# Will this change to a Trainium2 kernel pass its check?

The kernel runs 4 model parts in a row (aimv2, gmlpb, mamba370, rnnt) on the 8 cores of one Trainium2 chip. It is written with Tile and Bass and kept as a source tree under src/, which a build step joins into one file. The check builds it, runs it in the instruction-level simulator with the race detector on, and compares the outputs with a reference. The source before the change passes.

## The change

~~~diff
--- a/src/aimv2/dense.py
+++ b/src/aimv2/dense.py
@@ -9,7 +9,7 @@
 from src.gmlpb.loads import constants
 from src.mamba370 import weights
 EARLY = 4
-ISSUE = {1: "down01", 2: "win1", 4: "win2", 5: "down10"}
+ISSUE = {1: "win2", 2: "wout1"}
 def dense(k):
     nc = k.nc
     with section(k, "aimv2_dense"):
@@ -20,14 +20,14 @@
                 offset.row_sum(k, sums, 4 * h + c)
             k.stream.release(f"wp{h}", *sums.at[f"WS{4 * h + 3}"])
         diagonal = offset.diagonal(k, sums)
-        k.stream.issue("wzv")
+        k.stream.issue("down00")
         rows = constants(k, k.io[0])
         own.last_sums()
         own.sums(0)
         own.last_root()
         c = own.sums(1)
         k.pe.hold(nc.sync, c)
-        k.stream.issue("wpg")
+        k.stream.issue("down02")
         ready = [own.last_turn(k.bank[6])]
         own.root()
         for lane, c in ready:
@@ -35,15 +35,12 @@
         gate_up.ahead(k, 0, (k.bank[0], k.bank[1]))
         ready += own.turn((k.bank[7], k.bank[6]))
         gate_up.ahead(k, 1, (k.bank[2], k.bank[3]))
-        k.stream.take(nc.vector)
         nc.scalar.preload_act_table_set(SILU)
         def behind(g):
             if g in ISSUE:
                 k.stream.issue(ISSUE[g])
             if g == 1:
-                weights.halves(k)
-            if 2 <= g <= 4:
-                weights.fold(k, g - 2)
+                weights.half_taps(k)
         ready = gate_up.gate_up(k, ready, behind)
         nc.scalar.preload_act_table_set(LN_EXP)
         k.act(nc.scalar.activation(k["hf"][:], k["spread"][:, vectors.A_LOG], ACT.Exp))
@@ -79,7 +76,7 @@
         pairs = (k.bank[6], k.bank[4]), seconds[0:2]
         sums = gate_up.later(k, 0, pairs[0])
         k.pe.hold(nc.sync, sums[1])
-        k.stream.issue("wout1")
+        k.stream.issue("down10")
         gelued = list(dense_in.gelu_first(k, counts, banks))
         k.act.hold(nc.tensor, done[1])
         gate_up.later(k, 1, pairs[1], 0, EARLY)
--- a/src/common/vectors.py
+++ b/src/common/vectors.py
@@ -17,7 +17,7 @@
     "prow": (RECV + 8704, [128, 768], BF16),
     "hf": (CONST + 4352, [128, 4], F32),
     "h0": (CONST + 1664, [SEQ, 512], BF16),
-    "ghalf": (CONST + 4640, [128, 4], F32),
+    "arrived": (CONST + 4640, [1, 4], F32),
 }
 def column(k, name, n):
     return k["cols"][:, FIRST[name]:FIRST[name] + n]
--- a/src/gmlpb/dense_out.py
+++ b/src/gmlpb/dense_out.py
@@ -1,9 +1,10 @@
 from src.aimv2 import gate_up
-from src.aimv2.down import first_part, rest_out, rest_sums
+from src.aimv2.down import first_part
 from src.common.dims import ABC, ALU, LN_EXP
-from src.common.pe import Feed, warm
+from src.common.pe import warm
 from src.common.section import behind, finished, section
-from src.gmlpb.spatial import FIRST, LOADED
+from src.gmlpb.spatial import FIRST
+from src.mamba370 import weights
 from src.mamba370.own import norm_in, turned
 from src.rnnt import drive, loop
 def dense_out(k):
@@ -12,6 +13,7 @@
         nc.scalar.preload_act_table_set(LN_EXP)
         prod, y, out = k["prod"], k["y1"], k.bank[4]
         u, row = k["uT"], slice(96, 97)
+        gains = weights.gains(k)
         k.stream.ready(nc.tensor, "wout0", "wout1")
         nc.tensor.matmul(out[0:ABC, :], k["ones"][row, 0:ABC], k["brow"][row, 0:512], start=True, stop=False)
         for g in range(3):
@@ -22,6 +24,10 @@
                 for i in range(2):
                     half = slice(64 * i, 64 * i + 64)
                     dve.hold(nc.tensor, dve(nc.vector.tensor_tensor(prod[half, tiles], k["recv3_1"][half].rearrange("p (j i) t -> p i j t", i=2)[:, i], u[half, tiles], ALU.mult)))
+            if g == 0:
+                dve.hold(nc.sync)
+                k.stream.issue("wzv")
+                k.stream.take(nc.vector)
             for t in range(4 * g, 4 * g + 4):
                 mm = nc.tensor.matmul(out[0:ABC, :], prod[:, t, :], k[f"wout{t // 6}"][:, t % 6, :], start=False, stop=t == 11)
         c = pe(mm)
@@ -38,18 +44,31 @@
         finished(k, "y1T", (k.act, copied))
         multiplied = gate_up.later_mul(k, 1, (k.bank[5], k.bank[7]))
         finished(k, "hid", (dve, multiplied))
+        k.pool.hold(nc.tensor, gains)
+        vector, scalar = (nc.vector, dve), (nc.scalar, k.act)
+        folded = weights.fold(k, "pg", (k.bank[2], k.bank[4]), (scalar, vector))
+        dve.hold(nc.tensor, sent)
+        folded.append(weights.fold_dt(k, k.bank[0], *scalar))
+        k.stream.release("wpg", pe, pe.n)
+        dve.hold(nc.tensor, multiplied)
+        folded += weights.fold(k, "val", (k.bank[5], k.bank[7]), (scalar, vector))
         dve.hold(nc.vector, multiplied)
         first_part(k, k.bank[FIRST], summed)
+        for lane, c in folded[0:2]:
+            lane.hold(nc.tensor, c)
+        folded += weights.fold(k, "z", (k.bank[2], k.bank[4]), (scalar, scalar))
+        k.stream.release("wzv", pe, pe.n)
+        finished(k, "gdiag", (pe, pe.n))
+        finished(k, "wf", *folded)
         loop.first(k, k.bank[3])
         drive.bias_columns(k)
-        dve.hold(nc.tensor, multiplied)
-        rest = Feed(rest_sums(k, k.bank[2], 0, LOADED))
-        rest.drain()
         summed = pe.n
-        last = warm(k, k.bank[4], 1)
+        k.act.hold(nc.tensor, copied)
+        last = warm(k, k.bank[1], 1)
         k.pool(nc.gpsimd.memset(k["pre"][:, :, 0:4], 0.0))
-        rest_out(k, k.bank[2], summed, "x1_1")
-        finished(k, [f"bank{b}" for b in (0, 1, 2, 3, 5, FIRST, 7)], (pe, summed), (dve, dve.n), (k.act, copied))
-        finished(k, "bank4", (pe, last))
+        for b, at in zip((2, 4, 0, 5, 7, 2, 4), folded, strict=True):
+            finished(k, f"bank{b}", (pe, summed), at)
+        finished(k, ["bank3", "bank6"], (pe, summed), (dve, dve.n))
+        finished(k, "bank1", (pe, last), (k.act, copied))
         behind(k)
 
--- a/src/mamba370/loads.py
+++ b/src/mamba370/loads.py
@@ -10,6 +10,6 @@
     return lambda k: [(ALL, k.ins["mamba370_w_o"][1024 * h:1024 * h + 1024, 0:512].rearrange("(k p) n -> p k n", p=128))]
 def _own(k):
     return [(ALL, k.ins["mamba370_w_o"][bass.ds(k.core * 256, 256), 512:1024].rearrange("(f p) n -> p f n", p=128))]
-W_IN = [("wzv", [128, 2, 8, 256], _zv), ("wpg", [128, 8, 260], _pg), ("wf", [128, 4, 772], None)]
+W_IN = [("wpg", [128, 8, 260], _pg), ("wzv", [128, 2, 8, 256], _zv), ("wf", [128, 4, 772], None)]
 W_OUT = [*[(f"mwo{h}", [128, 8, 512], _out(h)) for h in range(2)], ("mwos", [128, 2, 512], _own)]
 
--- a/src/mamba370/plan.py
+++ b/src/mamba370/plan.py
@@ -3,6 +3,7 @@
 from src.common.dims import AB, BF16, CORES, F32
 from src.mamba370.config import DIM, T
 PLAN = {
+    "gdiag": (W + 59136, [128, 8, 128], BF16),
     "dtap": (W + 41856, [128, 16, 128], BF16),
     "dskip": (W + 45952, [128, 2, 128], BF16),
     "hn": (W + 16896, [AB, 512], BF16),
--- a/src/mamba370/sequence.py
+++ b/src/mamba370/sequence.py
@@ -109,7 +109,7 @@
             part.out(t, *(act if t % 2 else dve))
         k.pe.hold(nc.sync, opened)
         k.stream.issue("rin1")
-        left.take(6)
+        left.take(7)
         finished(k, ["bank3", "bank4", "bank6"], (k.pe, opened))
         finished(k, "bank0", (k.pe, k.pe.n))
         for t, b in enumerate((5, 1, 2, 7)):
--- a/src/mamba370/weights.py
+++ b/src/mamba370/weights.py
@@ -1,22 +1,37 @@
 from src.common.dims import ALU
 from src.common.vectors import SKIP, column
-def halves(k):
+PARTS = {"z": 0, "val": 256, "pg": 512}
+def half_taps(k):
     taps = column(k, "taps", 16)
     k.dve.hold(k.nc.vector)
     k.dve(k.nc.vector.tensor_scalar(taps, taps, 0.5, None, ALU.mult))
-    k.dve(k.nc.vector.tensor_scalar(k["ghalf"][:], column(k, "mamba370_g_a", 8)[:, 4:8], 0.5, None, ALU.mult))
-def fold(k, part):
-    nc, dve, wf, cols = k.nc, k.dve, k["wf"], column(k, "mamba370_g_a", 8)
-    name, src, n = ("wpg", k["wpg"], 260) if part == 2 else ("wzv", k["wzv"][:, part], 256)
-    k.stream.ready(nc.vector, name)
-    lo, g, half = 256 * part, k["ghalf"][:] if part == 0 else cols[:, 4:8], (0.5, ALU.mult) if part == 0 else (None,)
+def gains(k):
+    shape, g = [128, 8, 128], column(k, "mamba370_g_a", 8)
+    return k.pool(k.nc.gpsimd.tensor_tensor(k["gdiag"][:], k["ident"][:].unsqueeze(1).to_broadcast(shape), g.unsqueeze(2).to_broadcast(shape), ALU.mult))
+def _source(k, part):
+    return ("wpg", k["wpg"]) if part == "pg" else ("wzv", k["wzv"][:, part == "val"])
+def _copy(k, out, src, engine, lane, scale):
+    if engine is k.nc.scalar:
+        return lane, lane(engine.mul(out, src, scale))
+    return lane, lane(engine.tensor_scalar(out, src, scale, None, ALU.mult))
+def fold(k, part, banks, engines):
+    nc, out, lo = k.nc, [], PARTS[part]
+    name, src = _source(k, part)
+    k.stream.ready(nc.tensor, name)
+    for n, (bank, at) in enumerate(zip(banks, engines, strict=True)):
+        for i in range(2):
+            for half in (2 * n + i, 2 * n + i + 4):
+                last = nc.tensor.matmul(bank[:, 256 * i:256 * i + 256], k["gdiag"][:, half, :], src[:, half, 0:256], start=half < 4, stop=half >= 4)
+        k.pe.hold(at[0], k.pe(last))
+        out.append(_copy(k, k["wf"][:, 2 * n:2 * n + 2, lo:lo + 256], bank[:].rearrange("p (i f) -> p i f", i=2), *at, 0.5 if part == "z" else 1.0))
+    return out
+def fold_dt(k, bank, engine, lane):
+    nc = k.nc
     for kt in range(4):
-        last = nc.vector.tensor_scalar(wf[:, kt, lo:lo + n], src[:, kt, 0:n], cols[:, kt:kt + 1], half[0], ALU.mult, *half[1:])
-    dve(last)
-    dve.hold(nc.vector)
-    for kt in range(4):
-        last = nc.vector.scalar_tensor_tensor(wf[:, kt, lo:lo + n], src[:, kt + 4, 0:n], g[:, kt:kt + 1], wf[:, kt, lo:lo + n], ALU.mult, ALU.add)
-    k.stream.release(name, dve, dve(last), last=part > 0)
+        for half in (kt, kt + 4):
+            last = nc.tensor.matmul(bank[:, 4 * kt:4 * kt + 4], k["gdiag"][:, half, :], k["wpg"][:, half, 256:260], start=half < 4, stop=half >= 4)
+    k.pe.hold(engine, k.pe(last))
+    return _copy(k, k["wf"][:, :, 768:772], bank[:, 0:16].rearrange("p (t h) -> p t h", t=4), engine, lane, 1.0)
 def tap_diagonals(k):
     nc = k.nc
     for j in range(16):
--- a/src/rnnt/last.py
+++ b/src/rnnt/last.py
@@ -2,16 +2,15 @@
 from src.common.dims import LN_EXP, SIGMOID
 from src.common.pe import Feed
 from src.common.section import behind, finished, section
-from src.gmlpb.spatial import LOADED
 from src.mamba370 import own
 from src.rnnt import drive, loop, mlp
 LOADS = {0: "rup0", 2: "rup1", 3: "rdn0", 5: "rdn1"}
-FIRST = (2, 1, 0, 0, 0, 0, 0, 0, 0, 0)
-REST = (0, 0, 1, 1, 1, 0, 1, 1, 1, 1)
+FIRST = (1, 1, 0, 0, 0, 0, 0, 0, 0, 0)
+REST = (1, 1, 1, 1, 1, 1, 1, 1, 1, 2)
 def last(k):
     nc = k.nc
     with section(k, "last"):
-        rest = Feed(rest_sums(k, k.bank[5], LOADED, 22))
+        rest = Feed(rest_sums(k, k.bank[5], 0, 22))
         padded = k.pool(nc.gpsimd.memset(k["trC"][:], 0.0))
         gained = own.gained(k)
         product = Feed(own.w_out(k, gained, k.bank[2]))
--- a/src/schedule.py
+++ b/src/schedule.py
@@ -10,17 +10,17 @@
 from src.mamba370.sequence import sequence
 from src.rnnt.last import last
 from src.rnnt import loads as rnnt_loads
-LOADS = [*gmlpb_loads.POSITION, *aimv2_loads.FIRST, *mamba_loads.W_IN, *aimv2_loads.DOWN[0],
-         *gmlpb_loads.W_IN, gmlpb_loads.W_OUT[0], aimv2_loads.DOWN[1][0], gmlpb_loads.W_OUT[1], aimv2_loads.DOWN[1][1], mamba_loads.W_OUT[2], aimv2_loads.DOWN[1][2],
+LOADS = [*gmlpb_loads.POSITION, *aimv2_loads.FIRST, *aimv2_loads.DOWN[0], *gmlpb_loads.W_IN, *gmlpb_loads.W_OUT, aimv2_loads.DOWN[1][0],
+         *mamba_loads.W_IN, aimv2_loads.DOWN[1][1], mamba_loads.W_OUT[2], aimv2_loads.DOWN[1][2],
          *mamba_loads.W_OUT[:2], *rnnt_loads.GATES[2:], *rnnt_loads.GATES[:2], *rnnt_loads.DENSE]
 SLOT = [*range(14), 1,
         0, 2, 3,
-        4, 5, 6,
-        7, 0, 2, 14,
-        8, 10, 9,
-        0, 11, 13, 12,
-        2, 7, 1, 14,
-        10, 3, 13, 12, 0]
+        4, 5, 6, 14, 7,
+        8, 9, 4, 5,
+        6, 10, 11,
+        12, 13,
+        1, 7, 14, 9,
+        10, 5, 13, 12, 4]
 def run(k):
     attention(k)
     turn = "R e S t -> S e R t"
@@ -31,11 +31,11 @@
     exchange.send(k, *[(k[f"recv3_{q}"][:], k[f"send3_{q}"][:], "R f S t -> S f R t") for q in range(2)])
     dense_out(k)
     exchange.send(k, (k["recv4"][:], k["send4"][:], "R p q l -> S p R q l"))
-    arrived = k.nc.gpsimd.tensor_copy(k["ghalf"][0:1, 0:1], k["recv4"][0:1, 0, 0, 0:1])
+    arrived = k.nc.gpsimd.tensor_copy(k["arrived"][0:1, 0:1], k["recv4"][0:1, 0, 0, 0:1])
     early = outputs.gather_early(k, arrived)
     sequence(k)
     exchange.send(k, *[(k[f"recv5_{f}"][:], k[f"send5_{f}"][:], "R p S l -> S p R l") for f in range(2)])
-    arrived = k.nc.gpsimd.tensor_copy(k["ghalf"][0:1, 1:2], k["recv5_1"][0:1, 0, 0:1])
+    arrived = k.nc.gpsimd.tensor_copy(k["arrived"][0:1, 1:2], k["recv5_1"][0:1, 0, 0:1])
     with k.tc.issue_after(arrived.ins):
         exchange.send(k, *[(k[f"recvb_{i}"][:], k[f"sendb_{i}"][:], "R p S q l -> S p R q l") for i in range(2)])
     outputs.store_early(k, *early)
~~~

## Review

The diff rewrites the load order LOADS and the slot list SLOT in src/schedule.py and moves several stream.issue calls. This look reads src/schedule.py whole: which slots do the loads take, and in what order do the sections run?

~~~text
$ cat -n src/schedule.py | sed -n '1,60p'
1	from src.aimv2 import loads as aimv2_loads
2	from src.aimv2.attention import attention
3	from src.aimv2.dense import dense
4	from src.common import exchange, outputs
5	from src.gmlpb import loads as gmlpb_loads
6	from src.gmlpb.config import RUN
7	from src.gmlpb.dense_out import dense_out
8	from src.gmlpb.spatial import spatial
9	from src.mamba370 import loads as mamba_loads
10	from src.mamba370.sequence import sequence
11	from src.rnnt.last import last
12	from src.rnnt import loads as rnnt_loads
13	LOADS = [*gmlpb_loads.POSITION, *aimv2_loads.FIRST, *mamba_loads.W_IN, *aimv2_loads.DOWN[0],
14	         *gmlpb_loads.W_IN, gmlpb_loads.W_OUT[0], aimv2_loads.DOWN[1][0], gmlpb_loads.W_OUT[1], aimv2_loads.DOWN[1][1], mamba_loads.W_OUT[2], aimv2_loads.DOWN[1][2],
15	         *mamba_loads.W_OUT[:2], *rnnt_loads.GATES[2:], *rnnt_loads.GATES[:2], *rnnt_loads.DENSE]
16	SLOT = [*range(14), 1,
17	        0, 2, 3,
18	        4, 5, 6,
19	        7, 0, 2, 14,
20	        8, 10, 9,
21	        0, 11, 13, 12,
22	        2, 7, 1, 14,
23	        10, 3, 13, 12, 0]
24	def run(k):
25	    attention(k)
26	    turn = "R e S t -> S e R t"
27	    exchange.send(k, (k["recv1a"][:], k["send1a"][:], turn), (k["recv1b"][:], k["send1b"][:], turn))
28	    dense(k)
29	    exchange.send(k, (k["recv2"][:], k["gvn"][:].rearrange("p (s f) -> p s f", s=8), f"R (t q) S f -> S (R t) q f;t={RUN}"))
30	    spatial(k)
31	    exchange.send(k, *[(k[f"recv3_{q}"][:], k[f"send3_{q}"][:], "R f S t -> S f R t") for q in range(2)])
32	    dense_out(k)
33	    exchange.send(k, (k["recv4"][:], k["send4"][:], "R p q l -> S p R q l"))
34	    arrived = k.nc.gpsimd.tensor_copy(k["ghalf"][0:1, 0:1], k["recv4"][0:1, 0, 0, 0:1])
35	    early = outputs.gather_early(k, arrived)
36	    sequence(k)
37	    exchange.send(k, *[(k[f"recv5_{f}"][:], k[f"send5_{f}"][:], "R p S l -> S p R l") for f in range(2)])
38	    arrived = k.nc.gpsimd.tensor_copy(k["ghalf"][0:1, 1:2], k["recv5_1"][0:1, 0, 0:1])
39	    with k.tc.issue_after(arrived.ins):
40	        exchange.send(k, *[(k[f"recvb_{i}"][:], k[f"sendb_{i}"][:], "R p S q l -> S p R q l") for i in range(2)])
41	    outputs.store_early(k, *early)
42	    last(k)
43	    outputs.late(k, arrived)
~~~

The diff moves stream.issue, stream.take, stream.ready and stream.release calls. This look greps these names in all of src/: where is each load issued, awaited and released, and where is the stream class defined?

~~~text
$ grep -rnE 'stream\.|class Stream|left\.take|first_part|rest_sums|rest_out|LOADED' src
src/aimv2/down.py:10:        k.stream.ready(nc.tensor, f"down{n}{f // 8}")
src/aimv2/down.py:18:def first_part(k, bank, count):
src/aimv2/down.py:28:def rest_sums(k, bank, lo, hi):
src/aimv2/down.py:32:            k.stream.ready(nc.tensor, f"down{n}{f // 8}")
src/aimv2/down.py:41:            k.stream.release(f"down{n}{j}", k.pe, k.pe.n)
src/aimv2/down.py:42:def rest_out(k, bank, count, name):
src/aimv2/project.py:12:            k.stream.ready(nc.tensor, f"wo{h // 4}")
src/aimv2/project.py:28:                k.stream.release(f"wo{j}", k.pe, c)
src/aimv2/dense.py:21:            k.stream.release(f"wp{h}", *sums.at[f"WS{4 * h + 3}"])
src/aimv2/dense.py:23:        k.stream.issue("wzv")
src/aimv2/dense.py:30:        k.stream.issue("wpg")
src/aimv2/dense.py:38:        k.stream.take(nc.vector)
src/aimv2/dense.py:42:                k.stream.issue(ISSUE[g])
src/aimv2/dense.py:82:        k.stream.issue("wout1")
src/aimv2/attention.py:60:        k.stream.issue("wo0")
src/aimv2/attention.py:62:        k.stream.issue("up2")
src/aimv2/attention.py:104:        k.stream.issue("gate3")
src/aimv2/gate_up.py:20:            k.stream.ready(k.nc.tensor, name)
src/aimv2/gate_up.py:28:                k.stream.release(f"{m}{f // 4}", k.pe, k.pe.n)
src/aimv2/gate_up.py:30:                k.stream.release("gu5", k.pe, k.pe.n)
src/common/section.py:6:    k.stream.restart()
src/common/stream.py:4:class Stream:
src/gmlpb/dense_in.py:31:        k.stream.ready(nc.tensor, name)
src/gmlpb/dense_in.py:53:            k.stream.ready(nc.tensor, *[name for name, *_ in pieces])
src/gmlpb/dense_in.py:61:        k.stream.release(f"win{j}", pe, pe.n)
src/gmlpb/dense_out.py:2:from src.aimv2.down import first_part, rest_out, rest_sums
src/gmlpb/dense_out.py:6:from src.gmlpb.spatial import FIRST, LOADED
src/gmlpb/dense_out.py:15:        k.stream.ready(nc.tensor, "wout0", "wout1")
src/gmlpb/dense_out.py:29:            k.stream.release(f"wout{h}", pe, c)
src/gmlpb/dense_out.py:42:        first_part(k, k.bank[FIRST], summed)
src/gmlpb/dense_out.py:46:        rest = Feed(rest_sums(k, k.bank[2], 0, LOADED))
src/gmlpb/dense_out.py:51:        rest_out(k, k.bank[2], summed, "x1_1")
src/gmlpb/offset.py:6:    k.stream.ready(nc.scalar, name)
src/gmlpb/position.py:7:        k.stream.ready(g, name)
src/gmlpb/spatial.py:10:LOADED = 8
src/gmlpb/spatial.py:32:        k.first = Feed(first_pieces(k, 1, k.bank[FIRST], 0, LOADED))
src/mamba370/partial.py:13:        k.stream.ready(g, "mwos")
src/mamba370/sequence.py:6:from src.gmlpb.spatial import LOADED
src/mamba370/sequence.py:22:        k.stream.issue("rin0")
src/mamba370/sequence.py:74:        k.stream.release("wf", k.pe, k.pe.n)
(73 lines in all)
~~~

The grep put the Stream class in src/common/stream.py line 4, and src/schedule.py lines 13 to 23 gave the old load and slot lists. This look asks how ready, release, issue, take and restart count semaphores and how a reused slot waits for its previous tenant.

~~~text
$ cat -n src/common/stream.py | sed -n '1,80p'
1	from src.common.arena import RING, SLOT, SLOTS
2	from src.common.lanes import Lane
3	from src.common.section import finished
4	class Stream:
5	    def __init__(self, k, loads, slots):
6	        self.k, self.loads, self.next = k, loads, 0
7	        self.lane = [Lane(k.tc, f"slot{s}") for s in range(SLOTS + 1)]
8	        self.slot = {load[0]: s for load, s in zip(loads, slots, strict=True)}
9	        self.holder, self.freed = {}, set()
10	        self.credit, self.arrival = {}, {}
11	        k.lanes += self.lane
12	        k.loose |= set(self.lane)
13	    def restart(self):
14	        self.credit, self.arrival = {}, {}
15	    def take(self, engine):
16	        name, shape, _ = self.loads[self.next]
17	        s = self.slot[name]
18	        old = self.holder.get(s)
19	        assert old is None or old in self.freed, f"{name} would overwrite {old}, which is still in use"
20	        for lane, count in self.credit.pop(s, ()):
21	            lane.hold(engine, count)
22	        self.holder[s] = name
23	        self.next += 1
24	        return self.k.place(name, RING + SLOT * s, shape)
25	    def issue(self, upto):
26	        k = self.k
27	        while upto not in self.holder.values() or self.holder[self.slot[upto]] != upto:
28	            name, _, parts = self.loads[self.next]
29	            t, lane = self.take(k.nc.sync), self.lane[self.slot[name]]
30	            for where, src in parts(k):
31	                lane.dma(k.nc.sync.dma_start(out=t[where], in_=src))
32	            self.arrival[name] = lane.n
33	            finished(k, name, (lane, lane.n))
34	    def ready(self, engine, *names):
35	        for name in names:
36	            if name in self.arrival:
37	                self.lane[self.slot[name]].hold(engine, self.arrival[name])
38	    def release(self, name, lane, count, last=True, also=()):
39	        s = self.slot[name]
40	        arrived = [(self.lane[s], self.arrival[name])] if name in self.arrival else []
41	        finished(self.k, name, *arrived, (lane, count), *also)
42	        if last:
43	            self.credit[s] = ((lane, count), *also)
44	            self.freed.add(name)
~~~

The diff drops rest_sums and rest_out from dense_out and starts rest_sums in src/rnnt/last.py at 0. This look reads src/aimv2/down.py, where the grep found first_part and rest_sums: which pieces run when, and when are the down loads released?

~~~text
$ cat -n src/aimv2/down.py | sed -n '1,60p'
1	from src.common.dims import ABC, ALU, D
2	from src.common.pe import Feed
3	from src.common.section import finished
4	TILES = 22
5	def first_pieces(k, n, bank, lo=0, hi=TILES, cols=slice(0, 512), late=(TILES, 0)):
6	    nc = k.nc
7	    for f in range(lo, hi):
8	        if f == late[0]:
9	            k.dve.hold(nc.tensor, late[1])
10	        k.stream.ready(nc.tensor, f"down{n}{f // 8}")
11	        last = nc.tensor.matmul(bank[0:ABC, cols], k["hid"][:, f, 0:ABC], k[f"down{n}{f // 8}"][:, f % 8, cols], start=f == lo, stop=f == hi - 1)
12	        if f == hi - 1:
13	            k.pe(last)
14	        yield
15	def first_sums(k, *args, **kwargs):
16	    Feed(first_pieces(k, *args, **kwargs)).drain()
17	    return k.pe.n
18	def first_part(k, bank, count):
19	    k.pe.hold(k.nc.vector, count)
20	    finished(k, ["x1_0", "x1p"], (k.dve, k.dve(k.nc.vector.tensor_tensor(k["x1p"][:], bank[0:ABC, :], k["x1_0"][:, 512:1024], ALU.add))))
21	def first_out(k, n, bank, cols=slice(0, 512), count=None):
22	    k.pe.hold(k.nc.vector, count)
23	    place = slice(512 * n + cols.start, 512 * n + cols.stop)
24	    x = k["x1p"][:, cols] if n else k["x1_0"][:, place]
25	    c = k.dve(k.nc.vector.tensor_tensor(k["y0_0"][:, place], bank[0:ABC, cols], x, ALU.add))
26	    finished(k, "y0_0", (k.dve, c))
27	    return c
28	def rest_sums(k, bank, lo, hi):
29	    nc = k.nc
30	    for f in range(lo, hi):
31	        for n in range(2):
32	            k.stream.ready(nc.tensor, f"down{n}{f // 8}")
33	            last = nc.tensor.matmul(bank[D * n:D * n + D, :], k["hid"][:, f, ABC:ABC + D], k[f"down{n}{f // 8}"][:, f % 8, :], start=f == lo, stop=f == hi - 1)
34	        if f == hi - 1:
35	            k.pe(last)
36	        if f % 2:
37	            yield
38	def release(k, *pieces):
39	    for j in pieces:
40	        for n in range(2):
41	            k.stream.release(f"down{n}{j}", k.pe, k.pe.n)
42	def rest_out(k, bank, count, name):
43	    k.pe.hold(k.nc.vector, count)
44	    finished(k, name, (k.dve, k.dve(k.nc.vector.tensor_tensor(k[name][:], bank[:], k["x1_1"][:], ALU.add))))
~~~

The diff removes the import of LOADED from src/gmlpb/spatial.py, whose lines 10 and 32 the grep printed. This look asks what LOADED and FIRST bound, and which down weights the spatial section reads before the new issue points.

~~~text
$ cat -n src/gmlpb/spatial.py | sed -n '1,80p'
1	from src.aimv2 import gate_up
2	from src.aimv2.dense import EARLY
3	from src.aimv2.down import first_pieces
4	from src.common.dims import ALU
5	from src.common.pe import Feed
6	from src.common.section import behind, finished, section
7	from src.gmlpb.config import RUNS, parts
8	BANKS = (0, 3, 1, 2)
9	FIRST = 6
10	LOADED = 8
11	def spatial(k):
12	    nc, pe = k.nc, k.pe
13	    with section(k, "gmlpb_spatial"):
14	        recv, wposT = k["recv2"], k["wposT"]
15	        copied = []
16	        for q in range(2):
17	            for th in range(2):
18	                ps = k.bank[BANKS[2 * q + th]]
19	                for r in range(RUNS):
20	                    for rows, cols in parts(q):
21	                        mm = nc.tensor.matmul(ps[rows, 0:384], recv[:, r, cols], wposT[:, r, 384 * th:384 * th + 384], start=r == 0, stop=r == RUNS - 1)
22	                pe.hold(nc.vector, pe(mm))
23	                out, off = (t.rearrange("p (c t) -> p c t", c=4) for t in (ps[:, 0:384], k["goff"][:, q, 384 * th:384 * th + 384]))
24	                copied.append((k.dve, k.dve(nc.vector.scalar_tensor_tensor(k[f"send3_{q}"][:, 4 * th:4 * th + 4, :], out, k["ucols"][:, 12 + q:13 + q], off, ALU.mult, ALU.add))))
25	        for q in range(2):
26	            finished(k, f"send3_{q}", copied[2 * q + 1])
27	        for b, c in zip(BANKS, copied):
28	            finished(k, f"bank{b}", c)
29	        pair = (k.bank[5], k.bank[7])
30	        sums = gate_up.later(k, 1, pair, EARLY)
31	        gate_up.later_tanh(k, 1, pair[0], sums[0])
32	        k.first = Feed(first_pieces(k, 1, k.bank[FIRST], 0, LOADED))
33	        k.first.take(3)
34	        finished(k, f"bank{FIRST}", (pe, sums[1]))
35	        behind(k)
~~~

The changed hunks of src/gmlpb/dense_out.py print only parts of the section. This look reads the old file whole: which engines touch banks 0 to 7 before the new folds, and what do the names sent, copied, summed and multiplied hold?

~~~text
$ cat -n src/gmlpb/dense_out.py | sed -n '1,60p'
1	from src.aimv2 import gate_up
2	from src.aimv2.down import first_part, rest_out, rest_sums
3	from src.common.dims import ABC, ALU, LN_EXP
4	from src.common.pe import Feed, warm
5	from src.common.section import behind, finished, section
6	from src.gmlpb.spatial import FIRST, LOADED
7	from src.mamba370.own import norm_in, turned
8	from src.rnnt import drive, loop
9	def dense_out(k):
10	    nc, pe, dve = k.nc, k.pe, k.dve
11	    with section(k, "gmlpb_out"):
12	        nc.scalar.preload_act_table_set(LN_EXP)
13	        prod, y, out = k["prod"], k["y1"], k.bank[4]
14	        u, row = k["uT"], slice(96, 97)
15	        k.stream.ready(nc.tensor, "wout0", "wout1")
16	        nc.tensor.matmul(out[0:ABC, :], k["ones"][row, 0:ABC], k["brow"][row, 0:512], start=True, stop=False)
17	        for g in range(3):
18	            tiles = slice(4 * g, 4 * g + 4)
19	            if g < 2:
20	                dve.hold(nc.tensor, dve(nc.vector.tensor_tensor(prod[:, tiles], k["recv3_0"][:, tiles], u[:, tiles], ALU.mult)))
21	            else:
22	                for i in range(2):
23	                    half = slice(64 * i, 64 * i + 64)
24	                    dve.hold(nc.tensor, dve(nc.vector.tensor_tensor(prod[half, tiles], k["recv3_1"][half].rearrange("p (j i) t -> p i j t", i=2)[:, i], u[half, tiles], ALU.mult)))
25	            for t in range(4 * g, 4 * g + 4):
26	                mm = nc.tensor.matmul(out[0:ABC, :], prod[:, t, :], k[f"wout{t // 6}"][:, t % 6, :], start=False, stop=t == 11)
27	        c = pe(mm)
28	        for h in range(2):
29	            k.stream.release(f"wout{h}", pe, c)
30	        pe.hold(nc.vector, c)
31	        added = dve(nc.vector.tensor_tensor(y[:], out[0:ABC, :], k["y0_0"][:, 0:512], ALU.add))
32	        finished(k, "y1", (dve, added))
33	        k.first.drain()
34	        summed = pe.n
35	        sent = norm_in(k, added, k.bank[0])
36	        finished(k, "send4", (dve, sent))
37	        copied = turned(k, added, k.bank[1])
38	        finished(k, "y1T", (k.act, copied))
39	        multiplied = gate_up.later_mul(k, 1, (k.bank[5], k.bank[7]))
40	        finished(k, "hid", (dve, multiplied))
41	        dve.hold(nc.vector, multiplied)
42	        first_part(k, k.bank[FIRST], summed)
43	        loop.first(k, k.bank[3])
44	        drive.bias_columns(k)
45	        dve.hold(nc.tensor, multiplied)
46	        rest = Feed(rest_sums(k, k.bank[2], 0, LOADED))
47	        rest.drain()
48	        summed = pe.n
49	        last = warm(k, k.bank[4], 1)
50	        k.pool(nc.gpsimd.memset(k["pre"][:, :, 0:4], 0.0))
51	        rest_out(k, k.bank[2], summed, "x1_1")
52	        finished(k, [f"bank{b}" for b in (0, 1, 2, 3, 5, FIRST, 7)], (pe, summed), (dve, dve.n), (k.act, copied))
53	        finished(k, "bank4", (pe, last))
54	        behind(k)
~~~

The slot credit and arrival records in src/common/stream.py are dropped by restart, and down.py lines 30 to 37 run f from lo to hi and yield after odd f. How does src/common/section.py, which the stream imports, order tiles and banks across sections once restart has cleared them?

~~~text
$ cat -n src/common/section.py | sed -n '1,60p'
1	from contextlib import contextmanager
2	@contextmanager
3	def section(k, name):
4	    for lane in k.lanes:
5	        lane.restart()
6	    k.stream.restart()
7	    k.used, k.early, done = {}, {}, {}
8	    with k.tc.tile_critical(name=name, done=done):
9	        yield
10	        ends = [(lane, lane.n) for lane in k.lanes if lane.n and lane not in k.loose]
11	        for tensor_name, tensor in k.used.items():
12	            for lane, count in k.early.get(tensor_name, ends):
13	                done.setdefault((lane.sem, count), []).append(tensor[:])
14	        for lane in k.lanes:
15	            if lane.n:
16	                done.setdefault((lane.sem, lane.n), [])
17	    k.used = None
18	def finished(k, names, *at):
19	    last = {}
20	    for lane, count in at:
21	        last[lane] = max(count, last.get(lane, 0))
22	    at = tuple(last.items())
23	    for n in [names] if isinstance(names, str) else names:
24	        k.early[n] = at
25	def behind(k):
26	    t = k["scrap"]
27	    k.dve(k.nc.vector.memset(t[0:1, 0:1], 0.0))
28	    k.act(k.nc.scalar.copy(t[32:33, 0:1], k["eps"][32:33, :]))
29	    if k.pool.n:
30	        k.pool.hold(k.nc.gpsimd)
31	        k.pool(k.nc.gpsimd.memset(t[64:65, 0:1], 0.0))
~~~

section.py lines 4 to 16 showed each section clearing its lanes and exporting per-tile end counts, and line 24 has the last finished entry replace earlier ones. The diff adds gdiag at W + 59136: which tiles are placed near it, and where are W, CONST, RECV, RING and SLOT set?

~~~text
$ grep -rnE '^(W|CONST|RECV|RING|SLOT|SLOTS|TOP|STATE|[A-Z]+) = |\((W|KEEP|RING)( \+ [0-9]+)?, \[|, \((W|[A-Z]+) \+ (5[0-9]{4}|6[0-9]{4})|PLAN' src
src/main.py:2:from src.aimv2.plan import PLAN as AIMV2
src/main.py:3:from src.common.consts import PLAN as CONSTS
src/main.py:6:from src.common.vectors import PLAN as VECTORS
src/main.py:7:from src.gmlpb.plan import PLAN as GMLPB
src/main.py:8:from src.mamba370.plan import PLAN as MAMBA
src/main.py:9:from src.rnnt.plan import PLAN as RNNT
src/main.py:10:EIGHT = ("core_a", "core_b", "hbm")
src/aimv2/down.py:4:TILES = 22
src/aimv2/norm.py:6:ROOTS = {0: 1, 1: 2, 2: 3, 3: 4, 4: 6, 6: 8, 8: 10}
src/aimv2/config.py:3:TILES = 10
src/aimv2/config.py:4:CHUNKS = {"0a": (0, 256), "0b": (256, 256), "1": (512, 512), "2": (1024, 256)}
src/aimv2/config.py:5:BLOCKS = [(0, 512), (512, 512), (1024, 256)]
src/aimv2/config.py:6:VTILES = [(0, 4), (4, 4), (8, 2)]
src/aimv2/config.py:7:CLASSES = [(0, 0, 480, "send1a", 0, 8, 0, A), (0, 480, 32, "send1a", 0, 8, A, B), (1, 0, 256, "send1a", 0, 8, AB, C),
src/aimv2/plan.py:6:PLAN = {
src/aimv2/plan.py:7:    "hT": (W, [128, 8, T], BF16),
src/aimv2/plan.py:8:    "wqkv": (W + 20480, [128, 3, 8, 128], BF16),
src/aimv2/plan.py:9:    "qT": (W + 26624, [128, T], BF16),
src/aimv2/plan.py:10:    "kT": (W + 29184, [128, T], BF16),
src/aimv2/plan.py:11:    "v": (W + 31744, [128, 10, 128], BF16),
src/aimv2/plan.py:12:    "garows": (W + 34400, [128, 8], BF16),
src/aimv2/plan.py:14:    "stats1": (W + 34688, [128, 2, 16], F32),
src/aimv2/plan.py:15:    "junk": (W + 34816, [128, DIM], BF16),
src/aimv2/plan.py:16:    "squares": (W + 31744, [128, DIM], BF16),
src/aimv2/plan.py:21:    "diag": (W + 52736, [128, 4, 128], BF16),
src/aimv2/plan.py:22:    "rb": (W + 53760, [128, 512], F32),
src/aimv2/plan.py:31:    "x1_0": (W, [ABC, DIM], F32),
src/aimv2/plan.py:32:    "x1_1": (W + 4096, [128, 512], F32),
src/aimv2/plan.py:33:    "h2_0": (W + 6144, [ABC, DIM], BF16),
src/aimv2/plan.py:34:    "h2_1": (W + 8192, [128, 512], BF16),
src/aimv2/plan.py:35:    "h2T": (W + 9216, [128, 8, OWN], BF16),
src/aimv2/plan.py:36:    "y0_0": (W + 12352, [ABC, DIM], BF16),
src/aimv2/plan.py:37:    "y0_1": (W + 14400, [128, 512], BF16),
src/aimv2/plan.py:38:    "stats2": (W + 15424, [128, 16], F32),
src/aimv2/plan.py:39:    "hid": (W + 32768, [128, 22, OWN], BF16),
src/aimv2/plan.py:40:    "sg0": (W + 39808, [128, 3, OWN], BF16),
src/aimv2/plan.py:41:    "sg1": (W + 40768, [128, 3, OWN], BF16),
src/aimv2/plan.py:42:    "x1p": (W + 39808, [ABC, 512], F32),
src/aimv2/plan.py:43:    "dth": (W + 6144, [128, 5, D], BF16),
src/aimv2/plan.py:44:    "dpart": (W + 39808, [128, 5, D], F32),
(169 lines in all)
~~~

That pattern was cut at 40 lines: it showed hid at W + 32768 and x1_1 at W + 4096, and did not show the neighbours of gdiag. Narrowed: which tiles start from W + 48000 upward, what is the slot size, and what else lies at the end of the work area?

~~~text
$ grep -rnE '\(W \+ (4[5-9]|[5-9][0-9])[0-9]{3},|^(W|CONST|RECV|RING|SLOT|SLOTS|SEND|TAPS)\b.* = |^from src.common.arena|"(recv|send)[0-9]\w*": ' src
src/aimv2/plan.py:2:from src.common.arena import CONST, EXTRA, RECV
src/aimv2/plan.py:3:from src.common.arena import WORK as W
src/aimv2/plan.py:21:    "diag": (W + 52736, [128, 4, 128], BF16),
src/aimv2/plan.py:22:    "rb": (W + 53760, [128, 512], F32),
src/aimv2/plan.py:23:    "send1a": (RECV + 14848, [128, 8, ABC], BF16),
src/aimv2/plan.py:24:    "send1b": (EXTRA + 6144, [128, 8, D], BF16),
src/aimv2/plan.py:29:    "recv1a": (RECV, [128, 8, ABC], BF16),
src/aimv2/plan.py:30:    "recv1b": (RECV + 1536, [128, 8, D], BF16),
src/aimv2/plan.py:45:    "xo_0": (W + 59136, [ABC, DIM], BF16),
src/aimv2/plan.py:46:    "xo_1": (W + 61184, [128, 512], BF16),
src/schedule.py:16:SLOT = [*range(14), 1,
src/common/kit.py:1:from src.common.arena import Arena
src/common/arena.py:5:CONST = 0
src/common/arena.py:6:RECV = 6 * KB
src/common/arena.py:8:RING = 86 * KB
src/common/arena.py:9:SLOT = 8 * KB
src/common/arena.py:10:SLOTS = 14
src/common/stream.py:1:from src.common.arena import RING, SLOT, SLOTS
src/common/consts.py:1:from src.common.arena import CONST
src/common/vectors.py:2:from src.common.arena import CONST, RECV
src/gmlpb/plan.py:1:from src.common.arena import CONST, EXTRA, RECV, RING, SLOT
src/gmlpb/plan.py:2:from src.common.arena import WORK as W
src/gmlpb/plan.py:12:    "wdiag": (W + 62720, [ABC + 1, CORES, ABC], BF16),
src/gmlpb/plan.py:13:    "brow": (W + 47872, [128, HALF], BF16),
src/gmlpb/plan.py:14:    "gxn": (W + 50976, [ABC, DIM], BF16),
src/gmlpb/plan.py:15:    "ghT": (W + 52000, [128, 4, ABC], BF16),
src/gmlpb/plan.py:16:    "gstats": (W + 52768, [ABC, 32], F32),
src/gmlpb/plan.py:17:    "gv": (W + 52896, [ABC, HALF], BF16),
src/gmlpb/plan.py:18:    "send3_0": (W + 52896, [128, CORES, ABC], BF16),
src/gmlpb/plan.py:19:    "send3_1": (W + 54432, [128, CORES, ABC], BF16),
src/gmlpb/plan.py:20:    "prod": (W + 55968, [128, TILES, ABC], BF16),
src/gmlpb/plan.py:21:    "gvn": (W + 59040, [ABC, HALF], BF16),
src/gmlpb/plan.py:22:    "uT": (W + 62112, [128, TILES, ABC], BF16),
src/gmlpb/plan.py:23:    "recv2": (RECV + 2560, [128, RUNS, OURS], BF16),
src/gmlpb/plan.py:24:    "recv3_0": (RECV + 5632, [128, CORES, ABC], BF16),
src/gmlpb/plan.py:25:    "recv3_1": (RECV + 7168, [128, CORES, ABC], BF16),
src/mamba370/plan.py:1:from src.common.arena import CONST, EXTRA, RECV
src/mamba370/plan.py:2:from src.common.arena import WORK as W
src/mamba370/plan.py:7:    "dskip": (W + 45952, [128, 2, 128], BF16),
src/mamba370/plan.py:10:    "send4": (W + 18944, [128, 4, AB], BF16),
(71 lines in all)
~~~

The bounds near gdiag come from the grep above. src/rnnt/last.py has its Feed changed to rest_sums from 0 to 22 with new FIRST and REST counts; which lines drain the Feed, release the down weights and write the sums, and what x1_1 does it add?

~~~text
$ cat -n src/rnnt/last.py | sed -n '1,75p'
1	from src.aimv2.down import first_out, release, rest_out, rest_sums
2	from src.common.dims import LN_EXP, SIGMOID
3	from src.common.pe import Feed
4	from src.common.section import behind, finished, section
5	from src.gmlpb.spatial import LOADED
6	from src.mamba370 import own
7	from src.rnnt import drive, loop, mlp
8	LOADS = {0: "rup0", 2: "rup1", 3: "rdn0", 5: "rdn1"}
9	FIRST = (2, 1, 0, 0, 0, 0, 0, 0, 0, 0)
10	REST = (0, 0, 1, 1, 1, 0, 1, 1, 1, 1)
11	def last(k):
12	    nc = k.nc
13	    with section(k, "last"):
14	        rest = Feed(rest_sums(k, k.bank[5], LOADED, 22))
15	        padded = k.pool(nc.gpsimd.memset(k["trC"][:], 0.0))
16	        gained = own.gained(k)
17	        product = Feed(own.w_out(k, gained, k.bank[2]))
18	        product.take()
19	        own.squares(k, gained, 0, k.bank[1])
20	        product.take()
21	        scale = own.scale(k, own.squares(k, gained, 1, k.bank[1]), k.bank[1])
22	        product.drain()
23	        summed = k.pe.n
24	        k.first.take(2)
25	        nc.scalar.preload_act_table_set(SIGMOID)
26	        ready = own.add(k, scale, k.bank[2], summed, "y2T0")
27	        driven = drive.drive(k, ready)
28	        k.pool.hold(nc.vector, padded)
29	        at = {}
30	        def between(i):
31	            if i in LOADS:
32	                k.pe.hold(nc.sync)
33	                k.stream.issue(LOADS[i])
34	            if i in (0, 7):
35	                at["rows"] = own.rows(k, at.get("second", ready), k.bank[2], f"y2T{i // 7}")
36	            if i in (5, 6):
37	                at["sums"] = own.add_up(k, i - 5, k.bank[1])
38	            k.first.take(FIRST[i])
39	            if sum(FIRST[:i + 1]) == sum(FIRST) and "first" not in at:
40	                k.first.drain()
41	                at["first"] = k.pe.n
42	            rest.take(REST[i])
43	            if i == 9:
44	                at["rest"] = k.pe.n
45	                release(k, 0, 1, 2)
46	            if i == 8:
47	                mlp.early(k, ready)
48	        def after(i):
49	            if i in (0, 7):
50	                own.rows_out(k, at["rows"], k.bank[2], i // 7)
51	            if i == 2:
52	                first_out(k, 1, k.bank[0], count=at["first"])
53	            if i == 6:
54	                at["second"] = own.add(k, scale, k.bank[1], at["sums"], "y2T1")
55	            if i == 9:
56	                rest_out(k, k.bank[5], at["rest"], "y0_1")
57	        end = loop.loop(k, driven, between, after)
58	        nc.scalar.preload_act_table_set(LN_EXP)
59	        end = mlp.mlp(k, end)
60	        finished(k, "y3", (k.dve, end))
61	        behind(k)
~~~

rest_sums yields on odd f, giving 22 / 2 = 11 pieces, and the new REST sums to 9 * 1 + 2 = 11, as needed before release at i == 9. gdiag ends at 59136 + 8 * 128 * 2 = 61184, below uT at 62112. Hazards left: slots 4 to 7 reissued early in dense; banks 2, 4, 0, 5 and 7 in folds, bank 1 in warm. From the ISSUE hunk: when does src/aimv2/gate_up.py release each slot against behind(g)?

~~~text
$ cat -n src/aimv2/gate_up.py | sed -n '1,80p'
1	from src.common.dims import ABC, ACT, ALU, D, OWN
2	from src.common.lanes import Ring
3	AHEAD = [(0, 3), (3, 3)]
4	WHOLE = [(6, 2), (8, 2), (10, 2)]
5	PART = [(12, 5), (17, 5)]
6	GROUPS = AHEAD + WHOLE + PART
7	LATER = PART
8	FIRST, LAST, ALL = (0, ABC), (ABC, D), (0, OWN)
9	def _weight(k, which, f):
10	    if f < 20:
11	        name = f"{('gate', 'up')[which]}{f // 4}"
12	        return name, k[name][:, :, 128 * (f % 4):128 * (f % 4) + 128]
13	    return "gu5", k["gu5"][:, which, :, 128 * (f - 20):128 * (f - 20) + 128]
14	def _sums(k, pair, tiles, tokens, width, free=True):
15	    (f0, cnt), (t0, n) = tiles, tokens
16	    for f in range(f0, f0 + cnt):
17	        counts = []
18	        for which in range(2):
19	            name, w = _weight(k, which, f)
20	            k.stream.ready(k.nc.tensor, name)
21	            at = width * (f - f0) + (t0 if width == OWN else 0)
22	            for kt in range(8):
23	                last = k.nc.tensor.matmul(pair[which][:, at:at + n], w[:, kt, :], k["h2T"][:, kt, t0:t0 + n], start=kt == 0, stop=kt == 7)
24	            if f == f0 + cnt - 1 or f % 4 == 3:
25	                counts.append(k.pe(last))
26	        if free and (f % 4 == 3 or f == 21):
27	            for m in ("gate", "up") if f < 20 else ():
28	                k.stream.release(f"{m}{f // 4}", k.pe, k.pe.n)
29	            if f == 21:
30	                k.stream.release("gu5", k.pe, k.pe.n)
31	    return counts
32	def ahead(k, g, pair):
33	    _sums(k, pair, AHEAD[g], LAST, OWN, False)
34	def later(k, g, pair, lo=0, hi=None):
35	    f0, cnt = LATER[g]
36	    hi = cnt if hi is None else hi
37	    return _sums(k, [p[:, D * lo:] for p in pair], (f0 + lo, hi - lo), LAST, D)
38	def _tokens(g, bank):
39	    return bank[:, 0:D * LATER[g][1]].rearrange("p (i t) -> p i t", t=D)
40	def later_tanh(k, g, bank, count):
41	    k.pe.hold(k.nc.scalar, count)
42	    k.dve.hold(k.nc.scalar)
43	    return k.act(k.nc.scalar.activation(k["dth"][:, 0:LATER[g][1]], _tokens(g, bank), ACT.Tanh, scale=0.5))
44	def later_mul(k, g, pair, count=0):
45	    nc, (f0, cnt) = k.nc, LATER[g]
46	    part = k["dpart"][:, 0:cnt]
47	    k.dve(nc.vector.scalar_tensor_tensor(part, k["dth"][:, 0:cnt], 1.0, _tokens(g, pair[0]), ALU.add, ALU.mult))
48	    k.pe.hold(nc.vector, count)
49	    k.dve.hold(nc.vector)
50	    return k.dve(nc.vector.scalar_tensor_tensor(k["hid"][:, f0:f0 + cnt, ABC:OWN], part, 0.5, _tokens(g, pair[1]), ALU.mult, ALU.mult))
51	def later_out(k, g, pair, counts):
52	    k.act.hold(k.nc.vector, later_tanh(k, g, pair[0], counts[0]))
53	    return later_mul(k, g, pair, counts[1])
54	def gate_up(k, ready, behind):
55	    nc, act, dve, hid = k.nc, k.act, k.dve, k["hid"]
56	    banks = Ring([(k.bank[2 * i], k.bank[2 * i + 1]) for i in range(2)])
57	    for lane, c in ready:
58	        lane.hold(nc.tensor, c)
59	    sg_read = {}
60	    for g, (f0, cnt) in enumerate(GROUPS):
61	        pair = banks.take(nc.tensor)
62	        tokens, width = (FIRST, OWN) if g < 2 else (ALL, OWN) if g < 5 else (FIRST, ABC)
63	        read = _sums(k, pair, (f0, cnt), tokens, width, g < 5)
64	        sg = k[f"sg{g % 2}"][:].rearrange("p i t -> p (i t)")[:, 0:width * cnt].rearrange("p (i t) -> p i t", t=width)
65	        view = [p[:, 0:width * cnt].rearrange("p (i t) -> p i t", t=width) for p in pair]
66	        k.pe.hold(nc.scalar, read[0])
67	        if g >= 2:
68	            dve.hold(nc.scalar, sg_read[g - 2])
69	        c = act(nc.scalar.activation(sg, view[0], ACT.Silu))
70	        act.hold(nc.vector, c)
71	        k.pe.hold(nc.vector, read[1])
72	        sg_read[g] = dve(nc.vector.tensor_tensor(hid[:, f0:f0 + cnt, 0:width], sg, view[1], ALU.mult))
73	        banks.give((act, c), (dve, sg_read[g]))
74	        behind(g)
75	    return [sg_read[g] for g in range(len(GROUPS))]
~~~

gate_up.py lines 26 to 28 release gate0 and up0 at f 3, inside group 1, and gate1 and up1 at f 7, inside group 2, while the new ISSUE asks for win2 at g 1, and the three win loads take slots 4, 5, 6. Does slot 6 hold gate1 then? This look reads the order of FIRST, POSITION and W_IN in the loads files.

~~~text
$ grep -rnE '^(FIRST|POSITION|W_IN|W_OUT|DOWN|GATES|DENSE)\b|^ +\*?\[?.*f?"(wo|gate|up|gu5|win|wp)|for .* in .*"(gate|up)"|SLOT \*|SLOTS' src
src/aimv2/project.py:12:            k.stream.ready(nc.tensor, f"wo{h // 4}")
src/aimv2/project.py:14:                last = nc.tensor.matmul(k.bank[2][D * n:D * n + D, :], k["recv1b"][:, h, :], k[f"wo{h // 4}"][:, h % 4, 512 * n:512 * n + 512], start=h == 0, stop=h == 7)
src/aimv2/project.py:21:            last = nc.tensor.matmul(k.bank[n][0:ABC, :], k["recv1a"][:, h, :], k[f"wo{h // 4}"][:, h % 4, cols], start=h == 0, stop=h == 7)
src/aimv2/project.py:28:                k.stream.release(f"wo{j}", k.pe, c)
src/aimv2/dense.py:21:            k.stream.release(f"wp{h}", *sums.at[f"WS{4 * h + 3}"])
src/aimv2/dense.py:30:        k.stream.issue("wpg")
src/aimv2/dense.py:82:        k.stream.issue("wout1")
src/aimv2/attention.py:60:        k.stream.issue("wo0")
src/aimv2/attention.py:62:        k.stream.issue("up2")
src/aimv2/attention.py:104:        k.stream.issue("gate3")
src/aimv2/attention.py:110:        finished(k, ["wp0", "wp1"], (k.pool, permuted))
src/aimv2/attention.py:112:        finished(k, [f"wpp{t}" for t in range(8)], turned[-1])
src/aimv2/attention.py:114:        finished(k, "wposT", *turned)
src/aimv2/loads.py:7:    return lambda k: [((ALL, i), k.ins[f"aimv2_w_{m}"][:, lo:lo + n].rearrange("(k p) n -> p k n", p=128)) for i, m in enumerate(("gate", "up"))]
src/aimv2/loads.py:10:FIRST = [(f"wo{j}", [128, 4, 1024], _cols("aimv2_w_o", 0, 1024, 512 * j, 512 * j + 512)) for j in range(2)]
src/aimv2/loads.py:12:    FIRST += [(f"{m}{_j}", [128, 8, 512], _cols(f"aimv2_w_{m}", 512 * _j, 512)) for m in ("gate", "up")]
src/aimv2/loads.py:13:FIRST += [("gu5", [128, 2, 8, 256], _two(2560, 256))]
src/aimv2/loads.py:14:DOWN = [[(f"down{n}{j}", [128, 8, 512], _down(n, j, cnt)) for j, cnt in enumerate((8, 8, 6))] for n in range(2)]
src/aimv2/gate_up.py:8:FIRST, LAST, ALL = (0, ABC), (ABC, D), (0, OWN)
src/aimv2/gate_up.py:13:    return "gu5", k["gu5"][:, which, :, 128 * (f - 20):128 * (f - 20) + 128]
src/aimv2/gate_up.py:27:            for m in ("gate", "up") if f < 20 else ():
src/aimv2/gate_up.py:30:                k.stream.release("gu5", k.pe, k.pe.n)
src/common/arena.py:10:SLOTS = 14
src/common/arena.py:11:EXTRA = RING + SLOT * SLOTS
src/common/stream.py:1:from src.common.arena import RING, SLOT, SLOTS
src/common/stream.py:7:        self.lane = [Lane(k.tc, f"slot{s}") for s in range(SLOTS + 1)]
src/common/stream.py:24:        return self.k.place(name, RING + SLOT * s, shape)
src/common/vectors.py:5:FIRST = {"gmlpb_g_a0": 0, "gmlpb_b_a0": 4, "mamba370_g_a": 8, "mamba370_g_o": 16, "taps": 32, "rnnt_g_m": 48, "rnnt_b_m": 52, "rnnt_b_mup": 56,
src/gmlpb/dense_in.py:10:        out.append((f"win{f // 1024}", f % 1024, step))
src/gmlpb/dense_in.py:61:        k.stream.release(f"win{j}", pe, pe.n)
src/gmlpb/plan.py:7:    **{f"wpp{i}": (WPP[i], [ABC, RUNS, CORES * RUN], BF16) for i in range(8)},
src/gmlpb/plan.py:9:    "wposT": (W + 20480, [128, RUNS, T], BF16),
src/gmlpb/dense_out.py:15:        k.stream.ready(nc.tensor, "wout0", "wout1")
src/gmlpb/dense_out.py:26:                mm = nc.tensor.matmul(out[0:ABC, :], prod[:, t, :], k[f"wout{t // 6}"][:, t % 6, :], start=False, stop=t == 11)
src/gmlpb/dense_out.py:29:            k.stream.release(f"wout{h}", pe, c)
src/gmlpb/offset.py:5:    nc, name = k.nc, f"wp{t // 4}"
src/gmlpb/loads.py:23:POSITION = [(f"wp{h}", [ABC, 4, T], _w_pos(h)) for h in range(2)]
src/gmlpb/loads.py:24:W_IN = [(f"win{j}", [128, 4, 1024], _w_in(j)) for j in (1, 2, 0)]
src/gmlpb/loads.py:25:W_OUT = [(f"wout{h}", [128, 6, DIM], _w_out(h)) for h in range(2)]
src/gmlpb/position.py:6:        name = f"wp{t // 4}"
(58 lines in all)
~~~

The last look showed slot 6 holds gate1, yet W_IN runs win1, win2, win0 (gmlpb/loads.py line 24), so g 1 fills slots 4 and 5, and slot 6 waits for g 2. Pieces and bytes also agree. The bodies of own.turned, norm_in, warm and the plan over hid were not read. Does the check pass?

## Verdict

1. The change moves the w_in folds from VectorE in dense to matmuls in dense_out, reorders loads and slots, and leaves the rest sums to last. 2. Slots: take asserts that the old holder is freed (stream.py 19). FIRST puts wo0, wo1 in 2, 3, gate0, up0 in 4, 5, gate1, up1 in 6, 7. gate_up.py 26-28 frees 4, 5 in group 1 and 6, 7 in group 2. W_IN order is 1, 2, 0, so win2 at g 1 takes 4, 5; wout1 at g 2 takes 6, 14, 7. That wo1 is freed before down02 is likely; its release body was not read. 3. Later, wpg takes 9 (up2), wzv 4 (win1), wf 5 (win2); down slots 0, 2, 3, 8, 6, 11 are not reused before release. 4. REST sums to 11 pieces, 22 / 2, so the last increment precedes release. 5. gdiag spans W + 59136 to 61184: prod ends at 58272, uT starts at 62112; gvn was sent earlier. xo_0 also starts at W + 59136, and its use was not read. 6. Banks: fold of z waits for folded[0:2], banks 5, 7 for multiplied, bank 0 for sent, bank 1 for copied. Bank 4 needs PE after added, likely held in turned: the weightiest open point. hid is one tile still read in last before the change too, so its longer use is likely safe. 7. Columns, halves and the factor 0.5 match the old fold. Likely passes.

Forecast: passes.

## The check

~~~text
tile_stack_aimv2_gmlpb_mamba370_rnnt.py: 51 modules, 2300 lines
Relative error of output 0 in the simulator: 3.613e-03
Relative error of output 1 in the simulator: 5.555e-03
Relative error of output 2 in the simulator: 7.331e-03
Relative error of output 3 in the simulator: 8.584e-03
1 passed
~~~

## What the pass rests on

The check passed, with relative errors up to 8.584e-03. The diff has the z fold reuse banks 2 and 4, which pg used, behind holds on folded[0:2]. This look reads the changed src/gmlpb/dense_out.py: does any other hold on TensorE between the pg fold and the z fold cover the ScalarE copy out of bank 2?

~~~text
$ cat -n src/gmlpb/dense_out.py | sed -n '28,74p'
28	                dve.hold(nc.sync)
29	                k.stream.issue("wzv")
30	                k.stream.take(nc.vector)
31	            for t in range(4 * g, 4 * g + 4):
32	                mm = nc.tensor.matmul(out[0:ABC, :], prod[:, t, :], k[f"wout{t // 6}"][:, t % 6, :], start=False, stop=t == 11)
33	        c = pe(mm)
34	        for h in range(2):
35	            k.stream.release(f"wout{h}", pe, c)
36	        pe.hold(nc.vector, c)
37	        added = dve(nc.vector.tensor_tensor(y[:], out[0:ABC, :], k["y0_0"][:, 0:512], ALU.add))
38	        finished(k, "y1", (dve, added))
39	        k.first.drain()
40	        summed = pe.n
41	        sent = norm_in(k, added, k.bank[0])
42	        finished(k, "send4", (dve, sent))
43	        copied = turned(k, added, k.bank[1])
44	        finished(k, "y1T", (k.act, copied))
45	        multiplied = gate_up.later_mul(k, 1, (k.bank[5], k.bank[7]))
46	        finished(k, "hid", (dve, multiplied))
47	        k.pool.hold(nc.tensor, gains)
48	        vector, scalar = (nc.vector, dve), (nc.scalar, k.act)
49	        folded = weights.fold(k, "pg", (k.bank[2], k.bank[4]), (scalar, vector))
50	        dve.hold(nc.tensor, sent)
51	        folded.append(weights.fold_dt(k, k.bank[0], *scalar))
52	        k.stream.release("wpg", pe, pe.n)
53	        dve.hold(nc.tensor, multiplied)
54	        folded += weights.fold(k, "val", (k.bank[5], k.bank[7]), (scalar, vector))
55	        dve.hold(nc.vector, multiplied)
56	        first_part(k, k.bank[FIRST], summed)
57	        for lane, c in folded[0:2]:
58	            lane.hold(nc.tensor, c)
59	        folded += weights.fold(k, "z", (k.bank[2], k.bank[4]), (scalar, scalar))
60	        k.stream.release("wzv", pe, pe.n)
61	        finished(k, "gdiag", (pe, pe.n))
62	        finished(k, "wf", *folded)
63	        loop.first(k, k.bank[3])
64	        drive.bias_columns(k)
65	        summed = pe.n
66	        k.act.hold(nc.tensor, copied)
67	        last = warm(k, k.bank[1], 1)
68	        k.pool(nc.gpsimd.memset(k["pre"][:, :, 0:4], 0.0))
69	        for b, at in zip((2, 4, 0, 5, 7, 2, 4), folded, strict=True):
70	            finished(k, f"bank{b}", (pe, summed), at)
71	        finished(k, ["bank3", "bank6"], (pe, summed), (dve, dve.n))
72	        finished(k, "bank1", (pe, last), (k.act, copied))
73	        behind(k)
~~~

The lines showed between the pg and z folds two other explicit holds on TensorE, dve.hold(nc.tensor, sent) at line 50 and dve.hold(nc.tensor, multiplied) at line 53, both on the VectorE lane, so the ScalarE copy from bank 2 is covered only by lines 57 and 58 among the lines read. Does the race detector report bank 2 or 4 without them?

Lines 57 and 58 of src/gmlpb/dense_out.py make TensorE wait for the two pg copies into wf, ScalarE reading bank 2 and VectorE reading bank 4, before the z fold writes these banks again. TensorE waits for VectorE at line 53, but multiplied comes before the pg copy on that lane, and nothing read there waits for ScalarE. Without the two lines the z matmuls can overwrite sums still being copied, which the race detector should report on the bank, most likely bank 2, between TensorE and ScalarE.

~~~diff
--- a/src/gmlpb/dense_out.py
+++ b/src/gmlpb/dense_out.py
@@ -54,8 +54,6 @@
         folded += weights.fold(k, "val", (k.bank[5], k.bank[7]), (scalar, vector))
         dve.hold(nc.vector, multiplied)
         first_part(k, k.bank[FIRST], summed)
-        for lane, c in folded[0:2]:
-            lane.hold(nc.tensor, c)
         folded += weights.fold(k, "z", (k.bank[2], k.bank[4]), (scalar, scalar))
         k.stream.release("wzv", pe, pe.n)
         finished(k, "gdiag", (pe, pe.n))
~~~

The build should succeed and the run on 8 cores should likely end in a PsumBankConflict on bank 2: the z fold's TensorE matmul writing it against the ScalarE copy of the pg fold.

~~~text
tile_stack_aimv2_gmlpb_mamba370_rnnt.py: 51 modules, 2298 lines
E   concourse.bass_interp.WorkerRaceCondition: Worker process crashed during simulation: 1 (exit code 1), 2 (exit code 1), 3 (exit code 1), 4 (exit code 1), 5 (exit code 1), 6 (exit code 1), 7 (exit code 1), 8 (exit code 1)
E   Worker 1 raised bass_rust.PsumBankConflict: PSUM bank conflict (core 0): PE WRITE(bank2) and the earlier Activation READ(bank2) both use PSUM bank 2, partitions 0-31, and nothing orders them: the earlier instruction is Activation instruction #136 and engine PE is only synchronized with Activation instructions through #134. Two engines may not access one 2048-byte PSUM bank within the same 32-partition quadrant at the same time, reads included and whether or not their bytes overlap (here partitions 0-127 on Activation and 0-127 on PE): the bank is one single-ported RAM per partition and the hardware does not arbitrate. On trn2 the NEFF runs to completion and NRT reports TRAINIUM_NC_ERROR_TYPE_PSUM_COLLISION (NRT_EXEC_COMPLETED_WITH_ERR, code 1004), a colliding read can return corrupted data and a colliding Activation or DVE write is mostly dropped; measured for every pairing of a PE write, an Activation read or write and a DVE read or write in one block, clean across quadrants and across banks. Order the two with a semaphore wait, or put them on different banks. (neuron-cc's sched
E   Prior Instruction I-2663 : ACT Activation wait:S[dve]>=138 out=[dt.bfloat16@timed_kernel/wf_2601_set+512:[[3088, 128], [772, 2], [1, 256]]] in=[dt.float32@bank2_set:[[512, 128], [1, 512]], 0, 1, 0] func=ActivationFunctionType.Identity  update:S[act]++1 layer=timed_kernel
E   Current Instruction I-2698 :  PE Matmult out=[dt.float32@bank2_set:[[512, 128], [1, 256]]] in=[dt.bfloat16@timed_kernel/wzv_2598_set:[[4096, 128], [1, 256]], dt.bfloat16@timed_kernel/gdiag_2589_set:[[1024, 128], [1, 128]]] start_tensor_calc=True stop_tensor_calc=False tile_size=(128, 128) tile_position=(0, 0)  layer=timed_kernel
E   Prior READ AP: PhysicalAccessPattern(ap=[[512, 128], [1, 512]], offset=0, dtype=dt.float32, dynamic_ap_info=None, memref='bank2', memsetref='bank2_set', shape_register=None, bass_ap=None)
E   Current WRITE AP: PhysicalAccessPattern(ap=[[512, 128], [1, 256]], offset=0, dtype=dt.float32, dynamic_ap_info=None, memref='bank2', memsetref='bank2_set', shape_register=None, bass_ap=None)
E   Prior Instruction Traceback:
E     File "test_sim_stack_aimv2_gmlpb_mamba370_rnnt.py", line 1161, in test_tile_stack_aimv2_gmlpb_mamba370_rnnt
E       _rtest()
E     File "test_sim_stack_aimv2_gmlpb_mamba370_rnnt.py", line 867, in test_tile_stack_aimv2_gmlpb_mamba370_rnnt
E       _ret = tile_stack_aimv2_gmlpb_mamba370_rnnt_kernel(tc, ins, outs)
E     File "src/main.py:26, in tile_stack_aimv2_gmlpb_mamba370_rnnt_kernel
E       schedule__run(k)
E     File "src/schedule.py:32, in schedule__run
E       gmlpb_dense_out__dense_out(k)
E     File "src/gmlpb/dense_out.py:49, in gmlpb_dense_out__dense_out
E       folded = mamba370_weights__fold(k, "pg", (k.bank[2], k.bank[4]), (scalar, vector))
E     File "src/mamba370/weights.py:26, in mamba370_weights__fold
E       out.append(mamba370_weights___copy(k, k["wf"][:, 2 * n:2 * n + 2, lo:lo + 256], bank[:].rearrange("p (i f) -> p i f", i=2), *at, 0.5 if part == "z" else 1.0))
E     File "src/mamba370/weights.py:15, in mamba370_weights___copy
E       return lane, lane(engine.mul(out, src, scale))
E   Current Instruction Traceback:
E     File "test_sim_stack_aimv2_gmlpb_mamba370_rnnt.py", line 1161, in test_tile_stack_aimv2_gmlpb_mamba370_rnnt
E       _rtest()
E     File "test_sim_stack_aimv2_gmlpb_mamba370_rnnt.py", line 867, in test_tile_stack_aimv2_gmlpb_mamba370_rnnt
E       _ret = tile_stack_aimv2_gmlpb_mamba370_rnnt_kernel(tc, ins, outs)
E     File "src/main.py:26, in tile_stack_aimv2_gmlpb_mamba370_rnnt_kernel
E       schedule__run(k)
E     File "src/schedule.py:32, in schedule__run
E       gmlpb_dense_out__dense_out(k)
E     File "src/gmlpb/dense_out.py:57, in gmlpb_dense_out__dense_out
E       folded += mamba370_weights__fold(k, "z", (k.bank[2], k.bank[4]), (scalar, scalar))
E     File "src/mamba370/weights.py:24, in mamba370_weights__fold
E       last = nc.tensor.matmul(bank[:, 256 * i:256 * i + 256], k["gdiag"][:, half, :], src[:, half, 0:256], start=half < 4, stop=half >= 4)
E   (The other workers' errors are in this exception's `raised`, and on stderr.)
1 failed
~~~

## Why

In src/gmlpb/dense_out.py the pg fold and the z fold both sum in banks 2 and 4. Lines 57 and 58 hold TensorE until the pg copies, ScalarE's from bank 2 and VectorE's from bank 4, are done. With these lines the check passed. With both removed, worker 1 raised PsumBankConflict: TensorE's z matmul writing bank 2 against ScalarE's pg copy reading it, the copy being Activation #136 and TensorE synchronized only through #134. That run removed the holds for both banks together, so it does not isolate bank 4's; no run isolates the new load and slot order or the place of gdiag. Carry away: in these runs, TensorE's rewriting of bank 2 failed when nothing ordered it after ScalarE's read, and the version that held TensorE for the pg copies passed.

Read before the verdict: src/schedule.py:1-60, src/common/stream.py:1-80, src/aimv2/down.py:1-60, src/gmlpb/spatial.py:1-80, src/gmlpb/dense_out.py:1-60, src/common/section.py:1-60, src/rnnt/last.py:1-75, src/aimv2/gate_up.py:1-80.
